# Will this change to a Trainium2 kernel pass its check?

The kernel runs 3 model parts in a row (wan, longf, mobilellm) on the 8 cores of one Trainium2 chip. It is written with Tile and Bass and kept as a source tree under src/, which a build step joins into one file. The check builds it, runs it in the instruction-level simulator with the race detector on, and compares the outputs with a reference. The source before the change passes.

## The change

~~~diff
--- a/src/common/arena.py
+++ b/src/common/arena.py
@@ -2,24 +2,31 @@
 ARENA_BYTES = 206 * 1024
 RING_SLOTS, SLOT_BYTES = 18, 6144
 PAD = 64
+FAR = 5
 def round_up(n):
     return (n + PAD - 1) // PAD * PAD
 def plan(rows, stages, base):
     at = {s: i for i, s in enumerate(stages)}
-    todo = sorted(rows, key=lambda r: (at[r[3]] - at[r[4]], -nbytes(r[1], r[2])))
+    size_of = lambda r: round_up(nbytes(r[1], r[2]))
+    life = lambda r: at[r[4]] - at[r[3]] + 1
+    todo = sorted(rows, key=lambda r: (life(r) < len(stages), -life(r) * size_of(r), r[0]))
     placed, out = [], {}
     for name, shape, dtype, first, last in todo:
         lo, hi, size = at[first], at[last], round_up(nbytes(shape, dtype))
         assert lo <= hi and name not in out, name
-        taken = sorted((o, o + s) for o, s, a, b in placed if a <= hi and b >= lo)
-        offset = 0
-        for a, b in taken:
-            if a - offset >= size:
-                break
-            offset = max(offset, b)
-        assert offset + size <= base, f"{name}: {offset + size} bytes at {first}..{last}, of {base}"
-        placed.append((offset, size, lo, hi))
-        out[name] = (offset, shape, dtype)
+        best = None
+        for offset in sorted({0, *(o + s for o, s, _, _ in placed), *(o - size for o, _, _, _ in placed)}):
+            if offset < 0 or offset + size > base:
+                continue
+            gap = FAR
+            for o, s, a, b in placed:
+                if o < offset + size and offset < o + s:
+                    gap = min(gap, a - hi if a > hi else lo - b)
+            if gap > 0 and (best is None or gap > best[0]):
+                best = (gap, offset)
+        assert best, f"{name}: no {size} bytes at {first}..{last}"
+        placed.append((best[1], size, lo, hi))
+        out[name] = (best[1], shape, dtype)
     return out
 class Arena:
     def __init__(self, ctx, nc, rows, stages):
--- a/src/common/base.py
+++ b/src/common/base.py
@@ -16,7 +16,7 @@
 class Kit:
     def __init__(self, tc, ins, outs):
         self.tc, self.nc, self.ins, self.outs = tc, tc.nc, ins, outs
-        self.sb, self.stream, self.ranks = None, None, None
+        self.sb, self.stream, self.turn = None, None, 0
     def bank(self, b):
         return self.ps[b // 2][:, (b % 2) * 512:(b % 2) * 512 + 512]
     def pair(self, p):
--- a/src/common/exchange.py
+++ b/src/common/exchange.py
@@ -1,21 +1,24 @@
 from concourse.libnrt import CoreAddress
 from concourse.replica_groups import get_dma_mask_from_physical, get_hbm_peer, logical_to_physical_core_id
 from src.common.base import CORES, GROUPS, POOL, SP
+STREAMS = 3
+def broadcast(kit, dst, src, **word):
+    kit.turn += 1
+    with kit.tc.collective(replica_groups=GROUPS, shared_outs=[dst], sems=1, stream=f"chip{kit.turn % STREAMS}") as cc:
+        inc = cc.remote_dma_broadcast_einops(dst, src, remote_sem=cc.sems[0], **word)
+        cc.wait_inc(cc.sems[0], inc, acquire=[dst])
 def gather(kit, dst, src, pattern):
-    with kit.tc.collective(replica_groups=GROUPS, shared_outs=[dst], sems=1) as cc:
-        inc = cc.remote_dma_broadcast_einops(dst, src, remote_sem=cc.sems[0], repeat=pattern)
-        cc.wait_inc(cc.sems[0], inc, acquire=[dst])
+    broadcast(kit, dst, src, repeat=pattern)
 def scatter(kit, dst, src, pattern):
-    with kit.tc.collective(replica_groups=GROUPS, shared_outs=[dst], sems=1) as cc:
-        inc = cc.remote_dma_broadcast_einops(dst, src, remote_sem=cc.sems[0], rearrange=pattern)
-        cc.wait_inc(cc.sems[0], inc, acquire=[dst])
+    broadcast(kit, dst, src, rearrange=pattern)
 def swap(kit, pairs):
-    with kit.tc.collective(replica_groups=GROUPS, shared_outs=[dst for dst, _ in pairs], sems=1, alternate_barrier_sems=True) as cc:
+    outs = [dst for dst, _ in pairs]
+    with kit.tc.collective(replica_groups=GROUPS, shared_outs=outs, sems=1, alternate_barrier_sems=True, stream="pair") as cc:
         for arm in kit.tc.SwitchCoreId([POOL], n=128):
             peer = get_hbm_peer(arm.pa)
             for dst, src in pairs:
                 cc.remote_dma(dst, src, remote_sem=cc.sems[0], pid=peer.peer_pid, routing_id=peer.peer_routing_id, dma_engine_mask=peer.peer_dma_mask)
-        cc.wait_inc(cc.sems[0], 16 * len(pairs), acquire=[dst for dst, _ in pairs])
+        cc.wait_inc(cc.sems[0], 16 * len(pairs), acquire=outs)
 def to_rank0(arm):
     zero = logical_to_physical_core_id(arm.logical - arm.logical % CORES, arm.node_id_4)
     where = CoreAddress.from_physical(zero)
@@ -23,16 +26,15 @@
 def arrivals_at_rank0():
     masks = [get_dma_mask_from_physical(logical_to_physical_core_id(r, 0), logical_to_physical_core_id(0, 0)) for r in range(1, CORES)]
     return sum(bin(m).count("1") for m in masks)
-def collect(kit, pairs):
-    outs = [every for every, _ in pairs]
-    with kit.tc.collective(replica_groups=GROUPS, shared_outs=outs, sems=1, alternate_barrier_sems=True) as cc:
+def collect(kit, whole, parts):
+    with kit.tc.collective(replica_groups=GROUPS, shared_outs=[whole], sems=1, alternate_barrier_sems=True, stream="rank0") as cc:
         for arm in kit.tc.SwitchCoreId([POOL], n=128):
             me = arm.logical % CORES
-            for every, own in pairs if me else ():
-                cc.remote_dma(every[:, me], own, remote_sem=cc.sems[0], **to_rank0(arm))
+            for dst, src in parts(me) if me else ():
+                cc.remote_dma(dst, src, remote_sem=cc.sems[0], **to_rank0(arm))
             if not me:
                 cc.wait_entry_barrier(synchronizes=[])
-                cc.wait_inc(cc.sems[0], arrivals_at_rank0() * len(pairs), acquire=outs)
+                cc.wait_inc(cc.sems[0], arrivals_at_rank0() * len(parts(1)), acquire=[whole])
 def on_rank0(kit, body):
     for arm in kit.tc.SwitchCoreId([SP], n=128):
         if arm.logical % CORES == 0:
--- a/src/longf/config.py
+++ b/src/longf/config.py
@@ -15,7 +15,7 @@
     ("l_stat", [128, 32], F32, "l_qkv", "m_o"), ("l_mix", [128, T], BF, "l_attn", "l_o"), ("l_mix_all", [128, 8, OWN], BF, "l_attn", "l_o"),
     ("l_z", [OWN, D], F32, "l_o", "l_down"), ("l_x1", [OWN, D], F32, "l_o", "l_down"), ("l_x1b", [OWN, D], BF, "l_o", "l_o"),
     ("l_x1t", [128, KT, OWN], BF, "l_o", "l_up"), ("l_hid", [128, HT, OWN], BF, "l_up", "l_down"),
-    ("y1", [OWN, D], BF, "l_down", "m_o"), ("y1_all", [OWN, 8, D], BF, "l_down", "m_o"), ("l_sq", [OWN, D], BF, "l_down", "l_down"),
+    ("y1", [OWN, D], BF, "l_down", "m_o"), ("l_sq", [OWN, D], BF, "l_down", "l_down"),
 ]
 def loads(kit):
     ins, pid, out = kit.ins, kit.pid_sp, []
--- a/src/longf/rows.py
+++ b/src/longf/rows.py
@@ -106,8 +106,6 @@
         s.finish(dve, sb["y1"], sb["l_z"], sb["l_x1"], sb["l_gm"], sb["l_bm"], sb["l_stat"], sb["m_y"], kit.ps[0])
         s.finish(act, sb["l_sq"], sb["eps5"], sb["eps6"], sb["y1"])
         s.finish(pe, sb["l_hid"], sb["ident"], sb["ones_sq"], sb["l_brow"], sb["m_y"])
-def store(engine, kit):
-    out = kit.outs[1][:, :].rearrange("(r u) d -> u r d", u=OWN)
-    engine.dma_start(out=out[:, 1:8, :], in_=kit.sb["y1_all"][:, 1:8, :])
-    engine.dma_start(out=out[:, 0, :], in_=kit.sb["y1"][:])
+def rows_of(whole, y1, r):
+    return [(whole[OWN * r:OWN * (r + 1), :], y1[:])]
 
--- a/src/schedule.py
+++ b/src/schedule.py
@@ -8,7 +8,7 @@
 from src.longf import attention as l_attention, config as longf, enter as l_enter, rows as l_rows
 from src.mobilellm import attention as m_attention, config as mobilellm, enter as m_enter, rows as m_rows
 from src.wan import attention as w_attention, bias as w_bias, config as wan, cross, cross_output, ffn, memkv, mod, norm, output, qkv, query
-from src.wan.tokens import own, store_all
+from src.wan.tokens import own, rows_of
 FIRST, LAST = wan.STAGES[0], mobilellm.STAGES[-1]
 GROUPS_OF_LOADS = ("load_a", "load_x0", "load_x1", "load_b", "load_c", "load_d", "load_e", "load_f", "load_g", "load_h")
 def join_loads(first, second, third):
@@ -38,7 +38,6 @@
     consts.build(kit)
     mod.first(kit)
     nc.scalar.preload_act_table_set(EXP_SET)
-    memkv.keys(kit)
     norm.run(kit)
     norm.rope_tables(kit)
     qkv.keys(kit)
@@ -66,31 +65,39 @@
     nc, sb = kit.nc, kit.sb
     nc.scalar.preload_act_table_set(EXP_SET)
     l_attention.project(kit)
-    collect(kit, [(sb[f"y0_all_{h}"][:], sb[f"y0_{h}"][:]) for h in ("lo", "hi")])
+    halves = [sb["y0_lo"], sb["y0_hi"]]
+    y0 = nc.dram_tensor("y0_whole", list(kit.outs[0].shape), wan.BF)
+    collect(kit, y0[:, :], lambda r: rows_of(y0, halves, r))
     l_attention.attend(kit)
     with section(kit, "mobilellm loads") as s:
         m_enter.load(kit, s, nc.scalar)
     l_rows.output(kit)
-    on_rank0(kit, lambda engine: store_all(engine, kit.outs[0], [(sb[f"y0_all_{h}"], sb[f"y0_{h}"]) for h in ("lo", "hi")]))
+    store_whole(kit, 0, y0, rows_of(y0, halves, 0))
     m_enter.tables(kit)
     l_rows.up(kit)
     m_enter.fold_attention(kit)
     l_rows.down(kit)
     m_enter.spread(kit)
+    m_enter.fold_hidden(kit)
 def mobilellm_layer(kit):
     nc, sb = kit.nc, kit.sb
     nc.scalar.preload_act_table_set(EXP_SET)
-    collect(kit, [(sb["y1_all"][:], sb["y1"][:])])
     m_attention.project(kit)
-    m_enter.fold_hidden(kit)
+    y1 = nc.dram_tensor("y1_whole", list(kit.outs[1].shape), wan.BF)
+    collect(kit, y1[:, :], lambda r: l_rows.rows_of(y1, sb["y1"], r))
     m_attention.attend(kit)
-    on_rank0(kit, lambda engine: l_rows.store(engine, kit))
     m_rows.output(kit)
+    store_whole(kit, 1, y1, l_rows.rows_of(y1, sb["y1"], 0))
     m_rows.up(kit)
     m_rows.down(kit)
     m_rows.total(kit)
-    collect(kit, [(sb["y2_all"][:], sb["y2"][:])])
+    every = sb["y2_all"]
+    collect(kit, every[:], lambda r: [(every[:, r, :], sb["y2"][:])])
     on_rank0(kit, lambda engine: m_rows.store(engine, kit))
+def store_whole(kit, i, whole, own_rows):
+    for dst, src in own_rows:
+        kit.nc.sync.dma_start(out=dst, in_=src)
+    on_rank0(kit, lambda engine: engine.dma_start(out=kit.outs[i][:, :], in_=whole[:, :]))
 def run(tc, ins, outs):
     kit = Kit(tc, ins, outs)
     nc = kit.nc
--- a/src/wan/config.py
+++ b/src/wan/config.py
@@ -13,7 +13,7 @@
     **{f"wan_w_{n}": (None, GROUPED) for n in ("q", "k", "v", "ck", "cv")},
     **{f"wan_{n}": (GROUPED,) for n in ("b_q", "b_k", "b_v", "b_ck", "b_cv", "g_qn", "g_kn", "g_ckn")},
 }
-STAGES = ["w_mod", "w_mem", "w_ln", "w_qkv", "w_attn", "w_mix", "w_o", "w_cq", "w_cross", "w_co", "w_up", "w_down", "w_out"]
+STAGES = ["w_mod", "w_ln", "w_qkv", "w_attn", "w_mix", "w_o", "w_cq", "w_cross", "w_co", "w_up", "w_down", "w_out"]
 BUFFERS = [
     ("cond_rows", [12, 128], BF, "w_mod", "w_mod"), ("cond", [128, 12], BF, "w_mod", "w_attn"),
     ("vec_rows", [90, 128], BF, "w_mod", "w_mod"), ("vecs", [128, 90], F32, "w_mod", "w_up"),
@@ -21,18 +21,18 @@
     ("late", [128, 10], F32, "w_qkv", "w_qkv"), ("late_row", [10, 128], F32, "w_qkv", "w_attn"), ("late_rows", [80, 128], F32, "w_qkv", "w_mix"),
     ("gate_rows", [12, 2, 128], BF, "w_mix", "w_o"),
     ("mod", [128, 72], F32, "w_mod", "w_co"),
-    ("mem", [128, D], BF, "w_mod", "w_mem"), ("mem_t", [128, KT, 128], BF, "w_mem", "w_qkv"),
-    ("mk", [128, G], BF, "w_mem", "w_qkv"), ("memkv", [128, 6, 128], BF, "w_qkv", "w_attn"),
+    ("mem", [128, D], BF, "w_mod", "w_ln"), ("mem_t", [128, KT, 128], BF, "w_ln", "w_qkv"),
+    ("mk", [128, G], BF, "w_ln", "w_qkv"), ("memkv", [128, 6, 128], BF, "w_qkv", "w_attn"),
     ("memkv_all", [128, 8, 6, 128], BF, "w_qkv", "w_cross"),
     ("brow", [128, D], BF, "w_qkv", "w_down"), ("brow_g", [128, 768], BF, "w_mod", "w_qkv"),
-    ("g_q", [128, G], BF, "w_mod", "w_qkv"), ("g_k", [128, G], BF, "w_mod", "w_qkv"), ("g_ck", [128, G], BF, "w_mod", "w_mem"),
+    ("g_q", [128, G], BF, "w_mod", "w_qkv"), ("g_k", [128, G], BF, "w_mod", "w_qkv"), ("g_ck", [128, G], BF, "w_mod", "w_ln"),
     ("g_cq", [128, D], BF, "w_qkv", "w_cq"),
     ("x_half", [128, TILES, D], BF, "w_mod", "w_ln"), ("ln_stat", [128, 84], F32, "w_ln", "w_ln"), ("h_t", [128, KT, 512], BF, "w_ln", "w_qkv"),
     ("cos", [128, TILES, 64], BF, "w_mod", "w_ln"), ("sin", [128, TILES, 64], BF, "w_mod", "w_ln"),
     ("cos2", [128, TILES, 64, 2], BF, "w_ln", "w_qkv"), ("sin2", [128, TILES, 64, 2], BF, "w_ln", "w_qkv"),
     ("raw", [128, 2, TILES, G], BF, "w_qkv", "w_qkv"), ("rope_a", [128, 2, G], BF, "w_qkv", "w_qkv"), ("rope_b", [128, 2, G], BF, "w_qkv", "w_qkv"),
-    ("rot", [128, 2, TILES, G], BF, "w_qkv", "w_qkv"), ("square", [128, 512], BF, "w_mem", "w_cq"),
-    ("ssq", [128, 5], F32, "w_mem", "w_qkv"), ("sum_row", [5, 128], F32, "w_qkv", "w_qkv"), ("sum_rows", [40, 128], F32, "w_qkv", "w_qkv"),
+    ("rot", [128, 2, TILES, G], BF, "w_qkv", "w_qkv"), ("square", [128, 512], BF, "w_ln", "w_cq"),
+    ("ssq", [128, 5], F32, "w_ln", "w_qkv"), ("sum_row", [5, 128], F32, "w_qkv", "w_qkv"), ("sum_rows", [40, 128], F32, "w_qkv", "w_qkv"),
     ("rstd", [128, 5], F32, "w_qkv", "w_qkv"), ("rstd_q", [128, 4], F32, "w_attn", "w_attn"), ("stat", [128, 64], F32, "w_cross", "w_co"),
     ("diag4", [128, 4, 128], BF, "w_qkv", "w_cross"), ("diag_m", [128, 128], BF, "w_qkv", "w_qkv"),
     ("k_own", [128, HEADS, 512], BF, "w_qkv", "w_attn"), ("k_oth", [128, HEADS, 512], BF, "w_qkv", "w_attn"),
@@ -49,7 +49,7 @@
     ("x2_h", [128, D], BF, "w_co", "w_co"), ("h2", [128, KT, 128], BF, "w_co", "w_up"), ("h2_oth", [128, KT, 128], BF, "w_co", "w_up"),
     ("hid", [128, HT, 256], BF, "w_up", "w_down"), ("x2g", [128, HALF], F32, "w_down", "w_down"),
     *((f"part{i}{o}", [128, HALF], BF, "w_down", "w_down") for i in range(2) for o in ("", "_oth")),
-    *((f"y0_{h}", [128, HALF], BF, "w_down", "l_o") for h in ("lo", "hi")), *((f"y0_all_{h}", [128, 8, HALF], BF, "w_down", "l_o") for h in ("lo", "hi")),
+    *((f"y0_{h}", [128, HALF], BF, "w_down", "l_o") for h in ("lo", "hi")),
 ]
 def loads(kit):
     ins, pid, out = kit.ins, kit.pid_sp, []
--- a/src/wan/memkv.py
+++ b/src/wan/memkv.py
@@ -1,6 +1,5 @@
 from src.common.base import ACT, ALU
 from src.common.exchange import gather
-from src.common.lines import section
 from src.wan import config as C
 from src.wan.bias import bias_row
 def project(kit, s, name, psum):
@@ -11,27 +10,29 @@
             last = kit.nc.tensor.matmul(psum, lhsT=kit.sb["mem_t"][:, 6 * i + k, :], rhs=w[:, k, :], start=False, stop=i == 1 and k == 5)
         s.pe.did(last)
         s.drop(f"w_{name}{i}")
-def keys(kit):
+def turn_memory(kit, s):
     nc, sb = kit.nc, kit.sb
-    with section(kit, "wan memory keys") as s:
-        for q in range(3):
-            p = kit.bank16(q)
-            for j in range(4):
-                k = 4 * q + j
-                last = nc.tensor.transpose(p[:, j * 128:(j + 1) * 128], sb["mem"][:, k * 128:(k + 1) * 128], sb["ident"][:])
-            s.pe.did(last)
-            s.act.after(s.pe)
-            s.act.did(nc.scalar.activation(sb["mem_t"][:, 4 * q:4 * q + 4, :], p[:, 0:512].rearrange("p (a b) -> p a b", a=4), ACT.Copy))
-        s.pe.after(s.act)
-        p = kit.bank(3)[:, 0:C.G]
-        project(kit, s, "ck", p)
-        s.act.after(s.pe)
-        s.act.did(nc.scalar.activation(sb["square"][:, 0:C.G], p, ACT.Square, accum_out=sb["ssq"][:, 4:5]))
-        s.dve.after(s.act)
-        s.dve.did(nc.vector.tensor_tensor(out=sb["mk"][:], in0=p, in1=sb["g_ck"][:], op=ALU.mult))
-        s.finish(s.pe, sb["mem"], sb["mem_t"], sb["ident"], sb["ones_sq"], sb["brow_g"])
-        s.finish(s.act, sb["square"], sb["ssq"], kit.ps[0])
-        s.finish(s.dve, sb["mk"], sb["g_ck"], kit.ps[1])
+    for q in range(3):
+        p = kit.bank16(4 + q)
+        for j in range(4):
+            k = 4 * q + j
+            last = nc.tensor.transpose(p[:, j * 128:(j + 1) * 128], sb["mem"][:, k * 128:(k + 1) * 128], sb["ident"][:])
+        s.act.after(s.pe, s.pe.did(last))
+        s.act.did(nc.scalar.activation(sb["mem_t"][:, 4 * q:4 * q + 4, :], p[:, 0:512].rearrange("p (a b) -> p a b", a=4), ACT.Copy))
+    s.finish(s.pe, sb["mem"])
+    s.finish(s.act, kit.ps[2], kit.ps[3], sb["mem_t"])
+def keys(kit, s, psum):
+    nc, sb = kit.nc, kit.sb
+    s.pe.after(s.act)
+    project(kit, s, "ck", psum)
+    s.act.after(s.pe)
+    n = s.act.did(nc.scalar.activation(sb["square"][:, 0:C.G], psum, ACT.Square, accum_out=sb["ssq"][:, 4:5]))
+    s.finish(s.act, sb["square"], sb["ssq"])
+    def gain():
+        s.dve.after(s.act, n)
+        s.dve.did(nc.vector.tensor_tensor(out=sb["mk"][:], in0=psum, in1=sb["g_ck"][:], op=ALU.mult))
+        s.finish(s.dve, sb["mk"], sb["g_ck"], kit.ps[3])
+    return gain
 def values(kit, s, psum):
     project(kit, s, "cv", psum)
     s.act.after(s.pe)
--- a/src/wan/norm.py
+++ b/src/wan/norm.py
@@ -1,7 +1,7 @@
 from src.common.base import ACT, ALU
 from src.common.lines import section
 from src.common.norms import moments, normalize, rsqrt, stats
-from src.wan import config as C
+from src.wan import config as C, memkv
 from src.wan.mod import apply_first
 from src.wan.tokens import half
 def load(kit, s, piece):
@@ -48,9 +48,11 @@
         measure(0)
         a0 = act.n
         measure(1)
+        a1 = act.n
+        memkv.turn_memory(kit, s)
         divide(0, a0)
-        divide(1, act.n)
-        ready = apply_first(kit, s, kit.bank(4)[:, 0:24])
+        divide(1, a1)
+        ready = apply_first(kit, s, kit.bank(7)[:, 0:24])
         act.after(dve, ready)
         pe.after(dve, normal[1])
         for k in range(4):
@@ -63,8 +65,10 @@
                 turn(0, k + 4)
             if k == 5:
                 measure(3)
+                a3 = act.n
+        gain = memkv.keys(kit, s, kit.bank(7)[:, 0:C.G])
         divide(2, a2)
-        divide(3, act.n)
+        divide(3, a3)
         pe.after(dve, normal[3])
         for k in range(C.KT):
             turn(1, k)
@@ -72,7 +76,8 @@
                 modulate(1, k - 3)
         for k in range(C.KT - 3, C.KT):
             modulate(1, k)
-        s.finish(pe, sb["x_half"], sb["ident"], sb["ident_f"], sb["mod_a_rows"])
+        gain()
+        s.finish(pe, sb["x_half"], sb["ident"], sb["ident_f"], sb["mod_a_rows"], sb["ones_sq"], sb["brow_g"], sb["mem_t"])
         s.finish(dve, sb["h_t"], sb["mod"], sb["vecs"], kit.ps[0], kit.ps[1], kit.ps[2])
         s.finish(act, sb["h_t"], sb["ln_stat"], sb["eps6"], kit.ps[1], kit.ps[0])
 def rope_tables(kit):
--- a/src/wan/tokens.py
+++ b/src/wan/tokens.py
@@ -14,13 +14,13 @@
         (dst[64 * t + at:64 * t + at + n, :], src[ds(pid * (2 * n) + lo + n * t, n), :])
         for at, n, lo, _ in PARTS for t in range(2)
     ]
-def store_all(engine, dst, halves):
-    for at, n, lo, hi in PARTS:
-        view = dst[lo:hi, :].rearrange("(r a j) d -> a j r d", a=2, j=n)
+def rows_of(whole, halves, r):
+    out = []
+    for at, n, lo, _ in PARTS:
         for t in range(2):
-            rows = slice(64 * t + at, 64 * t + at + n)
-            for half, (every, own) in enumerate(halves):
-                cols = slice(half * every.shape[2], (half + 1) * every.shape[2])
-                engine.dma_start(out=view[t, :, 1:8, cols], in_=every[rows, 1:8, :])
-                engine.dma_start(out=view[t, :, 0, cols], in_=own[rows, :])
+            first = lo + 2 * n * r + n * t
+            for i, half in enumerate(halves):
+                cols = slice(i * half.shape[1], (i + 1) * half.shape[1])
+                out.append((whole[first:first + n, cols], half[64 * t + at:64 * t + at + n, :]))
+    return out
 
~~~

## Review

The diff moves the memory keys into the norm section of src/wan/norm.py and moves the modulation operand from bank 4 to bank 7. Which banks, engine orders and waits does that section have in lines 1 to 80 before the change?

~~~text
$ cat -n src/wan/norm.py | sed -n '1,80p'
1	from src.common.base import ACT, ALU
2	from src.common.lines import section
3	from src.common.norms import moments, normalize, rsqrt, stats
4	from src.wan import config as C
5	from src.wan.mod import apply_first
6	from src.wan.tokens import half
7	def load(kit, s, piece):
8	    x = kit.sb["x_half"]
9	    s.load(f"load_x{piece}", x, half(x, kit.ins["wan_x"], kit.pid_act % 2, slice(2 * piece, 2 * piece + 2)), kit.nc.scalar)
10	def load_rope(kit, s):
11	    for name in ("cos", "sin"):
12	        s.load("load_d", kit.sb[name], half(kit.sb[name], kit.ins[f"wan_{name}"], kit.pid_sp % 2))
13	def run(kit):
14	    nc, sb = kit.nc, kit.sb
15	    with section(kit, "wan first norm") as s:
16	        pe, dve, act = s.pe, s.dve, s.act
17	        st = [sb["ln_stat"][:, 21 * i:21 * i + 21] for i in range(C.TILES)]
18	        normal, turned, emptied = {}, {}, {}
19	        def measure(i):
20	            for c in range(3):
21	                stats(s, sb["x_half"][:, i, :], st[i], c, 3)
22	            moments(s, st[i], 3)
23	            act.after(dve)
24	            rsqrt(s, st[i][:, 20:21], st[i][:, 19:20], "eps6")
25	        def divide(i, n):
26	            dve.after(act, n)
27	            x = sb["x_half"][:, i, :]
28	            normal[i] = normalize(s, x, x, st[i][:, 18:19], st[i][:, 20:21])
29	        def turn(b, k):
30	            j = 12 * b + k
31	            p = kit.bank16(j % 4)[:, 0:256]
32	            if j >= 4:
33	                pe.after(*emptied[j - 4])
34	            for a in range(2):
35	                i = 2 * b + a
36	                last = nc.tensor.transpose(p[:, a * 128:(a + 1) * 128], sb["x_half"][:, i, k * 128:(k + 1) * 128], sb["ident"][:])
37	            turned[j] = pe.did(last)
38	        def modulate(b, k):
39	            j = 12 * b + k
40	            p, out = kit.bank16(j % 4)[:, 0:256], sb["h_t"][:, k, 256 * b:256 * b + 256]
41	            scale, shift = sb["mod"][:, 12 + k:13 + k], sb["mod"][:, k:k + 1]
42	            if k % 2:
43	                dve.after(pe, turned[j])
44	                emptied[j] = (dve, dve.did(nc.vector.tensor_scalar(out=out, in0=p, scalar1=scale, scalar2=shift, op0=ALU.mult, op1=ALU.add)))
45	            else:
46	                act.after(pe, turned[j])
47	                emptied[j] = (act, act.did(nc.scalar.activation(out, p, ACT.Identity, scale=scale, bias=shift)))
48	        measure(0)
49	        a0 = act.n
50	        measure(1)
51	        divide(0, a0)
52	        divide(1, act.n)
53	        ready = apply_first(kit, s, kit.bank(4)[:, 0:24])
54	        act.after(dve, ready)
55	        pe.after(dve, normal[1])
56	        for k in range(4):
57	            turn(0, k)
58	        measure(2)
59	        a2 = act.n
60	        for k in range(C.KT):
61	            modulate(0, k)
62	            if k + 4 < C.KT:
63	                turn(0, k + 4)
64	            if k == 5:
65	                measure(3)
66	        divide(2, a2)
67	        divide(3, act.n)
68	        pe.after(dve, normal[3])
69	        for k in range(C.KT):
70	            turn(1, k)
71	            if k >= 3:
72	                modulate(1, k - 3)
73	        for k in range(C.KT - 3, C.KT):
74	            modulate(1, k)
75	        s.finish(pe, sb["x_half"], sb["ident"], sb["ident_f"], sb["mod_a_rows"])
76	        s.finish(dve, sb["h_t"], sb["mod"], sb["vecs"], kit.ps[0], kit.ps[1], kit.ps[2])
77	        s.finish(act, sb["h_t"], sb["ln_stat"], sb["eps6"], kit.ps[1], kit.ps[0])
78	def rope_tables(kit):
79	    nc, sb = kit.nc, kit.sb
80	    with section(kit, "wan rotary tables") as s:
~~~

Lines 31, 40 and 53 show transposes in banks 0 to 3 and apply_first on bank 4, which the diff turns into bank 7, also given to memkv.keys. Line 5 imports apply_first from src/wan/mod.py: which engines write, read and finish that bank there, and with which waits?

~~~text
$ cat -n src/wan/mod.py | sed -n '1,80p'
1	from src.common.base import ACT, ALU, BF
2	from src.common.exchange import gather
3	from src.common.lines import section
4	from src.wan import config as C
5	def load(kit, s):
6	    sb, ins, act = kit.sb, kit.ins, kit.nc.scalar
7	    s.load("load_a", sb["cond_rows"], [(sb["cond_rows"][:], ins["wan_cond"][:, :].rearrange("o (a b) -> (o a) b", b=128))], act)
8	    rows, blocks = sb["vec_rows"], lambda x: x.rearrange("(a b) -> a b", b=128)
9	    s.load("load_a", rows, [
10	        (rows[0:72, :], blocks(ins["wan_b_mod"][:])), (rows[72:89, :], blocks(ins["wan_b_up"][0:2176])),
11	        (rows[89:90, :], blocks(ins["wan_b_up"][2112:2240])),
12	    ], act)
13	def columns(kit, s, names, per, blocks, psum):
14	    views = [s.weights(n) for n in names]
15	    for b in range(blocks):
16	        for k in range(C.KT):
17	            w = views[k // per][:, k % per, b * 128:(b + 1) * 128]
18	            last = kit.nc.tensor.matmul(psum[:, b:b + 1], lhsT=w, rhs=kit.sb["cond"][:, k:k + 1], start=k == 0, stop=k == C.KT - 1)
19	    s.pe.did(last)
20	    for n in names:
21	        s.drop(n)
22	def first(kit):
23	    nc, sb = kit.nc, kit.sb
24	    with section(kit, "wan modulation a") as s:
25	        pe, dve, act = s.pe, s.dve, s.act
26	        cond, vecs, cols, rows = kit.bank16(7)[:, 0:12], kit.bank16(6)[:, 0:90], kit.bank(5)[:, 0:3], kit.bank(4)[0:3, 0:128]
27	        pe.did(nc.tensor.transpose(cond, sb["cond_rows"][:, :], sb["ident"][0:12, 0:12]))
28	        act.after(pe)
29	        act.did(nc.scalar.activation(sb["cond"][:], cond, ACT.Silu))
30	        pe.did(nc.tensor.transpose(vecs, sb["vec_rows"][:, :], sb["ident"][0:90, 0:90]))
31	        dve.after(pe)
32	        dve.did(nc.vector.tensor_copy(sb["vecs"][:], vecs))
33	        s.finish(dve, sb["vecs"])
34	        pe.after(act)
35	        columns(kit, s, ["w_mod_a0", "w_mod_a1"], 6, 3, cols)
36	        dve.after(pe)
37	        dve.did(nc.vector.tensor_copy(sb["mod_a"][:], cols))
38	        pe.after(dve)
39	        pe.did(nc.tensor.transpose(rows, sb["mod_a"][:], sb["ident_f"][:]))
40	        dve.after(pe)
41	        dve.did(nc.vector.tensor_copy(sb["mod_a_row"][:], rows))
42	        s.finish(dve, sb["mod_a"], sb["mod_a_row"], kit.ps[3], kit.ps[2])
43	        s.finish(pe, sb["cond_rows"], sb["vec_rows"], sb["cond"], sb["ident"], sb["ident_f"])
44	    gather(kit, sb["mod_a_rows"][:], sb["mod_a_row"][:], "R p f -> S (R p) f")
45	def apply_first(kit, s, psum):
46	    nc, sb = kit.nc, kit.sb
47	    s.pe.did(nc.tensor.transpose(psum, sb["mod_a_rows"][:], sb["ident_f"][0:24, 0:24]))
48	    s.dve.after(s.pe)
49	    s.dve.did(nc.vector.tensor_tensor(out=sb["mod"][:, 0:24], in0=psum, in1=sb["vecs"][:, 0:24], op=ALU.add))
50	    s.dve.after(s.dve)
51	    return s.dve.did(nc.vector.tensor_scalar(out=sb["mod"][:, 12:24], in0=sb["mod"][:, 12:24], scalar1=1.0, scalar2=None, op0=ALU.add))
52	def second(kit, s, psum):
53	    columns(kit, s, ["w_mod_b0", "w_mod_b1", "w_mod_b2"], 4, 6, psum)
54	    s.dve.after(s.pe)
55	    return s.dve.did(kit.nc.vector.tensor_copy(kit.sb["late"][:, 4:10], psum))
56	def spread(kit):
57	    nc, sb = kit.nc, kit.sb
58	    with section(kit, "wan modulation spread") as s:
59	        pe, dve = s.pe, s.dve
60	        psum = kit.bank(7)[:, 0:80]
61	        pe.did(nc.tensor.transpose(psum, sb["late_rows"][:], sb["ident_f"][0:80, 0:80]))
62	        dve.after(pe)
63	        by_core = lambda x, n: x.rearrange("p (r b) -> p r b", b=n)
64	        dve.did(nc.vector.tensor_tensor(out=by_core(sb["mod"][:, 24:72], 6), in0=by_core(psum, 10)[:, :, 4:10], in1=by_core(sb["vecs"][:, 24:72], 6), op=ALU.add))
65	        pe.after(dve)
66	        for a, at in enumerate((24, 60)):
67	            p = kit.bank(6 - a)[0:12, 0:128]
68	            pe.did(nc.tensor.transpose(p, sb["mod"][:, at:at + 12], sb["ident_f"][:]))
69	            dve.after(pe)
70	            dve.did(nc.vector.tensor_copy(sb["gate_rows"][:, a, :], p))
71	        dve.did(nc.vector.tensor_scalar(out=sb["mod"][:, 48:60], in0=sb["mod"][:, 48:60], scalar1=1.0, scalar2=None, op0=ALU.add))
72	        s.finish(dve, sb["mod"], sb["gate_rows"], sb["vecs"], kit.ps[2], kit.ps[3])
73	        s.finish(pe, sb["ident_f"], sb["late_rows"])
74	    line = nc.dram_tensor("wan_gates", [2, C.D], BF)
75	    nc.scalar.dma_start(out=line[:, :].rearrange("a (b f) -> b a f", f=128), in_=sb["gate_rows"][:])
76	    for a, name in enumerate(("gate2", "gate5")):
77	        nc.scalar.dma_start(out=sb[name][:], in_=line[a, :].partition_broadcast(128))
~~~

Independently of apply_first, the new code calls s.pe.did, s.act.after(s.pe, value) and s.finish on the object of the section imported at line 2 of src/wan/norm.py. What do after, did, finish and drop do in src/common/lines.py?

~~~text
$ cat -n src/common/lines.py | sed -n '1,80p'
1	from contextlib import contextmanager
2	class Line:
3	    def __init__(self, engine, sem):
4	        self.engine, self.sem, self.n = engine, sem, 0
5	    def did(self, inst, by=1):
6	        inst.then_inc(self.sem, by)
7	        self.n += by
8	        return self.n
9	    def after(self, line, n=None):
10	        self.engine.wait_ge(line.sem, line.n if n is None else n)
11	class Section:
12	    def __init__(self, kit):
13	        nc, sem = kit.nc, kit.sems
14	        self.kit, self.done, self.loaded, self.read, self.groups = kit, {}, {}, {}, {}
15	        self.pe, self.dve, self.act = Line(nc.tensor, sem["pe"]), Line(nc.vector, sem["dve"]), Line(nc.scalar, sem["act"])
16	        self.pool, self.sp = Line(nc.gpsimd, sem["pool"]), Line(nc.sync, sem["sp"])
17	    def finish(self, line, *tensors, n=None):
18	        self.done.setdefault((line.sem, line.n if n is None else n), []).extend(t[:] for t in tensors)
19	    def load(self, group, tensor, parts, engine=None):
20	        engine = engine or self.kit.nc.sync
21	        sem = self.kit.sems[group]
22	        entry = self.groups.setdefault(group, [sem, 0, []])
23	        for dst, src in parts:
24	            engine.dma_start(out=dst, in_=src).then_inc(sem, 16)
25	            entry[1] += 16
26	        entry[2].append(tensor)
27	    def weights(self, name, line=None):
28	        stream = self.kit.stream
29	        slot = stream.slot(name)
30	        if slot in self.loaded:
31	            (line or self.pe).engine.wait_ge(stream.sems[slot], self.loaded[slot])
32	        return stream.get(name)
33	    def drop(self, name, line=None, n=None):
34	        stream, line = self.kit.stream, line or self.pe
35	        n = line.n if n is None else n
36	        slot = stream.slot(name)
37	        self.read[slot] = (line, n)
38	        self.sp.after(line, n)
39	        count = stream.release_into(name, self.loaded.get(slot, 0))
40	        if count:
41	            self.loaded[slot] = count
42	    def prefetch(self, count):
43	        stream = self.kit.stream
44	        for _ in range(count):
45	            slot, n = stream.start_into()
46	            self.loaded[slot] = n
47	    def keep(self, *names):
48	        stream = self.kit.stream
49	        for name in names:
50	            self.read[stream.slot(name)] = (self.pe, self.pe.n)
51	    def close(self):
52	        stream = self.kit.stream
53	        for slot, (line, n) in self.read.items():
54	            if slot not in self.loaded:
55	                self.finish(line, stream.slots[slot], n=n)
56	        for line in (self.pe, self.dve, self.act, self.pool, self.sp):
57	            if line.n:
58	                self.done.setdefault((line.sem, line.n), [])
59	        for sem, n, tensors in self.groups.values():
60	            self.done.setdefault((sem, n), []).extend(t[:] for t in tensors)
61	        for slot, n in self.loaded.items():
62	            self.done.setdefault((stream.sems[slot], n), []).append(stream.slots[slot][:])
63	@contextmanager
64	def section(kit, name):
65	    s = Section(kit)
66	    with kit.tc.tile_critical(name=name, done=s.done):
67	        yield s
68	        s.close()
~~~

Lines 9 and 10 of lines.py and lines 47 to 51 of mod.py: with the diff, apply_first reads bank 7 on DVE at line 49, a step before ready, and PE later waits for emptied[1], which lies after it, before keys would write the bank. Which stage order runs fold_hidden and the collects in src/schedule.py?

~~~text
$ cat -n src/schedule.py | sed -n '1,80p'
1	from contextlib import ExitStack
2	from src.common import consts
3	from src.common.arena import RING_SLOTS, Arena
4	from src.common.base import EXP_SET, Kit
5	from src.common.exchange import collect, on_rank0
6	from src.common.lines import section
7	from src.common.stream import Stream
8	from src.longf import attention as l_attention, config as longf, enter as l_enter, rows as l_rows
9	from src.mobilellm import attention as m_attention, config as mobilellm, enter as m_enter, rows as m_rows
10	from src.wan import attention as w_attention, bias as w_bias, config as wan, cross, cross_output, ffn, memkv, mod, norm, output, qkv, query
11	from src.wan.tokens import own, store_all
12	FIRST, LAST = wan.STAGES[0], mobilellm.STAGES[-1]
13	GROUPS_OF_LOADS = ("load_a", "load_x0", "load_x1", "load_b", "load_c", "load_d", "load_e", "load_f", "load_g", "load_h")
14	def join_loads(first, second, third):
15	    at = [load.name for load in second].index("l_down0")
16	    return first + second[:at] + third[:1] + second[at:] + third[1:]
17	def begin(kit):
18	    sb = kit.sb
19	    with section(kit, "loads") as s:
20	        s.prefetch(2)
21	        mod.load(kit, s)
22	        norm.load(kit, s, 0)
23	        norm.load(kit, s, 1)
24	        s.load("load_b", sb["mem"], [(sb["mem"][:], kit.ins["wan_mem"][:, :])], kit.nc.scalar)
25	        s.prefetch(2)
26	        w_bias.load(kit, s)
27	        consts.load(kit, s)
28	        s.prefetch(2)
29	        norm.load_rope(kit, s)
30	        s.prefetch(RING_SLOTS - 6)
31	def late_loads(kit):
32	    with section(kit, "late loads") as s:
33	        w_bias.load_late(kit, s, kit.nc.scalar)
34	        s.load("load_e", kit.sb["x_own"], own(kit.sb["x_own"], kit.ins["wan_x"], kit.pid_act), kit.nc.scalar)
35	def wan_layer(kit):
36	    nc = kit.nc
37	    begin(kit)
38	    consts.build(kit)
39	    mod.first(kit)
40	    nc.scalar.preload_act_table_set(EXP_SET)
41	    memkv.keys(kit)
42	    norm.run(kit)
43	    norm.rope_tables(kit)
44	    qkv.keys(kit)
45	    qkv.values(kit)
46	    qkv.turned_keys(kit)
47	    late_loads(kit)
48	    qkv.queries(kit)
49	    memkv.share(kit)
50	    w_attention.run(kit)
51	    mod.spread(kit)
52	    output.run(kit)
53	    query.run(kit)
54	    cross.run(kit)
55	    cross_output.run(kit)
56	    with section(kit, "longf loads") as s:
57	        l_enter.load(kit, s, nc.scalar)
58	    ffn.up(kit)
59	    ffn.send(kit, 0)
60	    ffn.keep_own(kit, 0)
61	    l_enter.vectors(kit)
62	    l_enter.hand_over(kit)
63	    ffn.send(kit, 1)
64	    ffn.keep_own(kit, 1)
65	def longf_layer(kit):
66	    nc, sb = kit.nc, kit.sb
67	    nc.scalar.preload_act_table_set(EXP_SET)
68	    l_attention.project(kit)
69	    collect(kit, [(sb[f"y0_all_{h}"][:], sb[f"y0_{h}"][:]) for h in ("lo", "hi")])
70	    l_attention.attend(kit)
71	    with section(kit, "mobilellm loads") as s:
72	        m_enter.load(kit, s, nc.scalar)
73	    l_rows.output(kit)
74	    on_rank0(kit, lambda engine: store_all(engine, kit.outs[0], [(sb[f"y0_all_{h}"], sb[f"y0_{h}"]) for h in ("lo", "hi")]))
75	    m_enter.tables(kit)
76	    l_rows.up(kit)
77	    m_enter.fold_attention(kit)
78	    l_rows.down(kit)
79	    m_enter.spread(kit)
80	def mobilellm_layer(kit):
~~~

The earlier lines do not show how the tiles get their addresses; the diff rewrites plan in src/common/arena.py. How does the Arena class place tiles, and does Tile see the overlap of two rows with disjoint stages?

~~~text
$ cat -n src/common/arena.py | sed -n '1,80p'
1	from src.common.base import BF, F32, U8, nbytes
2	ARENA_BYTES = 206 * 1024
3	RING_SLOTS, SLOT_BYTES = 18, 6144
4	PAD = 64
5	def round_up(n):
6	    return (n + PAD - 1) // PAD * PAD
7	def plan(rows, stages, base):
8	    at = {s: i for i, s in enumerate(stages)}
9	    todo = sorted(rows, key=lambda r: (at[r[3]] - at[r[4]], -nbytes(r[1], r[2])))
10	    placed, out = [], {}
11	    for name, shape, dtype, first, last in todo:
12	        lo, hi, size = at[first], at[last], round_up(nbytes(shape, dtype))
13	        assert lo <= hi and name not in out, name
14	        taken = sorted((o, o + s) for o, s, a, b in placed if a <= hi and b >= lo)
15	        offset = 0
16	        for a, b in taken:
17	            if a - offset >= size:
18	                break
19	            offset = max(offset, b)
20	        assert offset + size <= base, f"{name}: {offset + size} bytes at {first}..{last}, of {base}"
21	        placed.append((offset, size, lo, hi))
22	        out[name] = (offset, shape, dtype)
23	    return out
24	class Arena:
25	    def __init__(self, ctx, nc, rows, stages):
26	        region = ctx.enter_context(nc.sbuf_tensor("arena", [128, ARENA_BYTES], U8))
27	        base = nc.lookup_mloc(region).addr
28	        self.ring = [
29	            nc.alloc_sbuf_tensor_at(f"ring{i}", [128, SLOT_BYTES // 2], BF, offset=base + i * SLOT_BYTES)
30	            for i in range(RING_SLOTS)
31	        ]
32	        above = base + RING_SLOTS * SLOT_BYTES
33	        self.of = {
34	            name: nc.alloc_sbuf_tensor_at(name, list(shape), dtype, offset=above + offset)
35	            for name, (offset, shape, dtype) in plan(rows, stages, ARENA_BYTES - RING_SLOTS * SLOT_BYTES).items()
36	        }
37	        self.ps = [ctx.enter_context(nc.psum_tensor(f"ps{i}", [128, 1024], F32)) for i in range(4)]
38	    def __getitem__(self, name):
39	        return self.of[name]
~~~

The diff adds stream= to tc.collective in src/common/exchange.py, and the earlier lines do not show its meaning. Where do the library and its stubs treat stream, alternate_barrier_sems and the entry barrier of a collective?

~~~text
$ grep -rnE 'alternate_barrier_sems|def collective|stream=|stream:|def wait_entry_barrier|def remote_dma' lib/concourse
(library or docs, not printed)
~~~

src/common/arena.py places rows by declared stage and gives a reused byte range to rows with disjoint stages; the library grep pointed to bass.py 1303 and 1458 for barrier sets. fold_hidden moves earlier: which tiles does it use, with which declared stages, and how do y1, y0_lo, store and dram tiles appear across src?

~~~text
$ grep -rnE '"m_[a-z0-9_]+", \[|"y[12]|def (fold_hidden|spread|tables|fold_attention|load|project|attend|output)|^STAGES|PARTS =|^    \([0-9]+, [0-9]|OWN =|dram_tensor|CORES|GROUPS =' src/mobilellm
src/mobilellm/config.py:7:STAGES = ["m_in", "m_qkv", "m_attn", "m_o", "m_up", "m_down", "m_out"]
src/mobilellm/config.py:9:    ("m_wqkv", [128, KT, 320], BF, "l_up", "m_qkv"), ("m_wffn", [128, KT, 768], BF, "l_out", "m_up"),
src/mobilellm/config.py:10:    ("m_cos", [128, 4, 32], BF, "l_o", "l_up"), ("m_sin", [128, 4, 32], BF, "l_o", "l_up"),
src/mobilellm/config.py:11:    ("m_cos2", [128, 4, 64], BF, "l_up", "m_qkv"), ("m_sin2", [128, 4, 64], BF, "l_up", "m_qkv"),
src/mobilellm/config.py:12:    ("m_y", [OWN, 768], BF, "l_down", "l_down"), ("m_ys", [128, 6, OWN], BF, "l_down", "m_in"), ("m_yt", [128, 8, 6, OWN], BF, "l_down", "m_qkv"),
src/mobilellm/config.py:13:    ("m_xt", [128, 6, 8, OWN], BF, "m_qkv", "m_qkv"),
src/mobilellm/config.py:14:    ("m_ra", [128, 2, 256], BF, "m_qkv", "m_qkv"), ("m_rb", [128, 2, 256], BF, "m_qkv", "m_qkv"), ("m_rot", [128, 4, 6, 64], BF, "m_qkv", "m_qkv"),
src/mobilellm/config.py:15:    ("m_qa", [128, T], BF, "m_qkv", "m_attn"), ("m_qb", [64, T], BF, "m_qkv", "m_attn"), ("m_k", [128, T], BF, "m_qkv", "m_attn"),
src/mobilellm/config.py:16:    ("m_v", [128, 4, 64], BF, "m_qkv", "m_attn"),
src/mobilellm/config.py:17:    ("m_mix", [128, 2, 640], BF, "l_up", "m_o"), ("m_mix_all", [128, 2, 8, OWN], BF, "m_attn", "m_o"),
src/mobilellm/config.py:18:    ("m_x1", [OWN, D], F32, "m_o", "m_out"), ("m_sq", [OWN, D], BF, "m_o", "m_o"), ("m_h", [OWN, D], BF, "m_o", "m_o"), ("m_hs", [128, KT, OWN], BF, "m_o", "m_up"),
src/mobilellm/config.py:19:    ("m_ht", [128, 8, KT, OWN], BF, "m_o", "m_up"), ("m_sg", [128, 3, T], BF, "m_up", "m_up"), ("m_hid", [128, 3, T], BF, "m_up", "m_down"),
src/mobilellm/config.py:21:    ("y2", [OWN, D], BF, "m_out", "m_out"), ("y2_all", [OWN, 8, D], BF, "m_out", "m_out"),
src/mobilellm/config.py:23:def loads(kit):
src/mobilellm/config.py:31:    def output(r):
src/mobilellm/rows.py:9:def output(kit):
src/mobilellm/rows.py:27:            act.after(dve, dve.did(nc.vector.tensor_tensor(out=sb["m_x1"][:, cut(c)], in0=banks[c], in1=sb["y1"][:, cut(c % 2)], op=ALU.add)))
src/mobilellm/rows.py:36:        s.finish(dve, sb["m_x1"], sb["y1"], sb["l_stat"], sb["m_h"], kit.ps[0], kit.ps[1])
src/mobilellm/rows.py:104:            dve.did(nc.vector.tensor_tensor(out=sb["y2"][:, cut(c)], in0=p, in1=sb["m_x1"][:, cut(c)], op=ALU.add))
src/mobilellm/rows.py:106:        s.finish(dve, sb["y2"], sb["m_x1"], kit.ps[0], kit.ps[1])
src/mobilellm/rows.py:109:    out, every = kit.outs[2], kit.sb["y2_all"]
src/mobilellm/enter.py:5:def load(kit, s, engine):
src/mobilellm/enter.py:8:def tables(kit):
src/mobilellm/enter.py:17:def spread(kit):
src/mobilellm/enter.py:20:def fold_attention(kit):
src/mobilellm/enter.py:28:def fold_hidden(kit):
src/mobilellm/attention.py:20:def project(kit):
src/mobilellm/attention.py:76:def attend(kit):
~~~

The printed lines of the library grep gave no definition of the tc.collective stream. Which pages of docs explain streams, barrier semaphores and the order between collectives of different streams?

~~~text
$ grep -rnE 'stream|barrier set|alternate_barrier' docs
(library or docs, not printed)
~~~

The meaning of stream stays open. src/mobilellm/config.py lines 12 and 13 put m_yt at l_down to m_qkv and m_xt at m_qkv alone. Which tiles and banks does fold_hidden in enter.py write, and are they alive at l_down?

~~~text
$ cat -n src/mobilellm/enter.py | sed -n '1,50p'
1	from src.common.base import ALU
2	from src.common.exchange import gather
3	from src.common.lines import section
4	from src.mobilellm import config as C
5	def load(kit, s, engine):
6	    for name in ("cos", "sin"):
7	        s.load("load_h", kit.sb[f"m_{name}"], [(kit.sb[f"m_{name}"][:], kit.ins[f"mobilellm_{name}"][:, :].rearrange("(i p) d -> p i d", p=128))], engine)
8	def tables(kit):
9	    nc, sb = kit.nc, kit.sb
10	    with section(kit, "mobilellm tables") as s:
11	        for a in range(2):
12	            cut = slice(32 * a, 32 * a + 32)
13	            s.dve.did(nc.vector.tensor_copy(sb["m_cos2"][:, :, cut], sb["m_cos"][:]))
14	            s.dve.did(nc.vector.tensor_scalar(out=sb["m_sin2"][:, :, cut], in0=sb["m_sin"][:], scalar1=-1.0 if a == 0 else 1.0, scalar2=None, op0=ALU.mult))
15	        s.dve.did(nc.vector.memset(sb["m_mix"][:], 0.0))
16	        s.finish(s.dve, sb["m_cos"], sb["m_sin"], sb["m_cos2"], sb["m_sin2"], sb["m_mix"])
17	def spread(kit):
18	    flat = lambda x, dims: x[:].rearrange(f"{dims} f u -> {dims} (f u)")
19	    gather(kit, flat(kit.sb["m_yt"], "p r"), flat(kit.sb["m_ys"], "p"), "R p f -> S p R f")
20	def fold_attention(kit):
21	    sb = kit.sb
22	    with section(kit, "mobilellm gain a") as s:
23	        w = s.weights("m_qkv", s.dve)
24	        for k in range(C.KT):
25	            s.dve.did(kit.nc.vector.tensor_scalar(out=sb["m_wqkv"][:, k, :], in0=w[:, k, :], scalar1=sb["l_vecs"][:, 26 + k:27 + k], scalar2=None, op0=ALU.mult))
26	        s.drop("m_qkv", s.dve)
27	        s.finish(s.dve, sb["m_wqkv"], sb["l_vecs"])
28	def fold_hidden(kit):
29	    sb = kit.sb
30	    with section(kit, "mobilellm gain m") as s:
31	        for k in range(C.KT):
32	            if k % 3 == 0:
33	                w = s.weights(f"m_up{k // 3}", s.dve)
34	            s.dve.did(kit.nc.vector.tensor_scalar(out=sb["m_wffn"][:, k, :], in0=w[:, k % 3, :], scalar1=sb["l_vecs"][:, 35 + k:36 + k], scalar2=None, op0=ALU.mult))
35	        for i in range(3):
36	            s.drop(f"m_up{i}", s.dve)
37	        s.finish(s.dve, sb["m_wffn"], sb["l_vecs"])
~~~

The former library grep gave lines 1303 and 1458 of bass.py for the barrier sets, and its printed lines no definition of the stream of tc.collective. Which lines of tile.py and of the Tile stubs handle collective, shared_outs and its barrier keys?

~~~text
$ grep -rnE 'SETS_IN_TURN|shared_outs|[^_a-z]stream[^a-z_].*(collective|barrier|order|key)' lib/concourse/bass.py
(library or docs, not printed)
~~~

enter.py lines 28 to 37 show that fold_hidden reads l_vecs and writes m_wffn, declared from l_out, with no PSUM bank; bass.py shows only a barrier key table. Which stages, tile lives, PARTS rows, bank views and swap users do these names have over src?

~~~text
$ grep -rnE '^STAGES|^PARTS|^    \([0-9]+, [0-9]+, |"l_vecs", |"mod_a_rows", |"ones_sq", |"ident_?f?", \[|def bank16|ps\[b|y0_(lo|hi|\{h)|(gather|scatter|swap|collect|on_rank0)\(|"w_mem"|OWN, |T = ' src
src/wan/tokens.py:3:PARTS = ((0, URGENT, 384, 1024), (URGENT, LATE, 0, 384))
src/wan/config.py:7:HT = 18
src/wan/config.py:16:STAGES = ["w_mod", "w_mem", "w_ln", "w_qkv", "w_attn", "w_mix", "w_o", "w_cq", "w_cross", "w_co", "w_up", "w_down", "w_out"]
src/wan/config.py:20:    ("mod_a", [128, 3], F32, "w_mod", "w_mod"), ("mod_a_row", [3, 128], F32, "w_mod", "w_ln"), ("mod_a_rows", [24, 128], F32, "w_mod", "w_ln"),
src/wan/config.py:24:    ("mem", [128, D], BF, "w_mod", "w_mem"), ("mem_t", [128, KT, 128], BF, "w_mem", "w_qkv"),
src/wan/config.py:25:    ("mk", [128, G], BF, "w_mem", "w_qkv"), ("memkv", [128, 6, 128], BF, "w_qkv", "w_attn"),
src/wan/config.py:28:    ("g_q", [128, G], BF, "w_mod", "w_qkv"), ("g_k", [128, G], BF, "w_mod", "w_qkv"), ("g_ck", [128, G], BF, "w_mod", "w_mem"),
src/wan/config.py:34:    ("rot", [128, 2, TILES, G], BF, "w_qkv", "w_qkv"), ("square", [128, 512], BF, "w_mem", "w_cq"),
src/wan/config.py:35:    ("ssq", [128, 5], F32, "w_mem", "w_qkv"), ("sum_row", [5, 128], F32, "w_qkv", "w_qkv"), ("sum_rows", [40, 128], F32, "w_qkv", "w_qkv"),
src/wan/config.py:52:    *((f"y0_{h}", [128, HALF], BF, "w_down", "l_o") for h in ("lo", "hi")), *((f"y0_all_{h}", [128, 8, HALF], BF, "w_down", "l_o") for h in ("lo", "hi")),
src/wan/cross_output.py:45:    swap(kit, [(sb["h2_oth"][:], sb["h2"][:])])
src/wan/mod.py:44:    gather(kit, sb["mod_a_rows"][:], sb["mod_a_row"][:], "R p f -> S (R p) f")
src/wan/attention.py:36:        scatter(kit, sb[f"mix_all{h}"][:], sb[f"mix{h}"][:], "R p S j -> S p R j")
src/wan/ffn.py:66:    swap(kit, [(sb[f"part{half}_oth"][:], sb[f"part{half}"][:])])
src/wan/ffn.py:69:    y0 = sb["y0_hi" if half else "y0_lo"]
src/wan/memkv.py:48:    gather(kit, flat(kit.sb["memkv_all"], "p r"), flat(kit.sb["memkv"], "p"), "R p f -> S p R f")
src/wan/qkv.py:60:    gather(kit, sb["sum_rows"][:], sb["sum_row"][:], "R p f -> S (R p) f")
src/wan/qkv.py:101:    swap(kit, [(sb["k_oth"][:], sb["k_own"][:]), (sb["v_oth"][:], sb["v_own"][:])])
src/wan/qkv.py:125:    gather(kit, sb["late_rows"][:], sb["late_row"][:], "R p f -> S (R p) f")
src/mobilellm/config.py:3:T, D, HID, OWN, KT, FIRST = 512, 1152, 3072, 80, 9, 128
src/mobilellm/config.py:7:STAGES = ["m_in", "m_qkv", "m_attn", "m_o", "m_up", "m_down", "m_out"]
src/mobilellm/config.py:12:    ("m_y", [OWN, 768], BF, "l_down", "l_down"), ("m_ys", [128, 6, OWN], BF, "l_down", "m_in"), ("m_yt", [128, 8, 6, OWN], BF, "l_down", "m_qkv"),
src/mobilellm/config.py:18:    ("m_x1", [OWN, D], F32, "m_o", "m_out"), ("m_sq", [OWN, D], BF, "m_o", "m_o"), ("m_h", [OWN, D], BF, "m_o", "m_o"), ("m_hs", [128, KT, OWN], BF, "m_o", "m_up"),
src/mobilellm/config.py:21:    ("y2", [OWN, D], BF, "m_out", "m_out"), ("y2_all", [OWN, 8, D], BF, "m_out", "m_out"),
src/mobilellm/rows.py:5:from src.common.rows import OWN, turn_rows
src/mobilellm/rows.py:13:        banks, views, ends = [kit.bank(c)[0:OWN, 0:384] for c in range(3)], {}, [0, 0, 0]
src/mobilellm/rows.py:24:        st = sb["l_stat"][0:OWN, :]
src/mobilellm/rows.py:40:    gather(kit, flat(sb["m_ht"], "p r"), flat(sb["m_hs"], "p"), "R p f -> S p R f")
src/mobilellm/rows.py:90:        scatter(kit, sb[f"m_part_all{j}"][:], sb[f"m_part{j}"][:], "R p m (S u) -> S p R m u")
src/mobilellm/rows.py:96:            p = kit.bank(c)[0:OWN, 0:384]
src/mobilellm/enter.py:19:    gather(kit, flat(kit.sb["m_yt"], "p r"), flat(kit.sb["m_ys"], "p"), "R p f -> S p R f")
src/mobilellm/attention.py:84:    scatter(kit, sb["m_mix_all"][:], sb["m_mix"][:], "R p a (S u) -> S p a R u")
src/schedule.py:12:FIRST, LAST = wan.STAGES[0], mobilellm.STAGES[-1]
src/schedule.py:69:    collect(kit, [(sb[f"y0_all_{h}"][:], sb[f"y0_{h}"][:]) for h in ("lo", "hi")])
src/schedule.py:74:    on_rank0(kit, lambda engine: store_all(engine, kit.outs[0], [(sb[f"y0_all_{h}"], sb[f"y0_{h}"]) for h in ("lo", "hi")]))
src/schedule.py:83:    collect(kit, [(sb["y1_all"][:], sb["y1"][:])])
src/schedule.py:87:    on_rank0(kit, lambda engine: l_rows.store(engine, kit))
src/schedule.py:92:    collect(kit, [(sb["y2_all"][:], sb["y2"][:])])
src/schedule.py:93:    on_rank0(kit, lambda engine: m_rows.store(engine, kit))
src/common/base.py:9:EXP_SET = "natural_log_exp_and_others"
(74 lines in all)
~~~

The earlier lookup in bass.py gave lines 1767 and 1768, which go through a table of barrier semaphores whose keys hold a stream, not what remote_dma asks of a DRAM destination. Which lines of the collective part of Tile state rules for streams, DRAM destinations or increments per remote transfer?

~~~text
$ grep -rnE 'def (remote_dma|collective)\b|`stream`|stream (name|must|is|may|takes)|streams? .*(entry barrier|barrier)|barrier.* streams?|DRAM.*remote_dma|remote_dma.*DRAM' lib/concourse
(library or docs, not printed)
~~~

The last lines place mod_a_rows at w_mod to w_ln, show w_mem in src/wan/config.py alone among printed lines, and tile.py 619-624 gives collectives in different streams on the same groups separate barrier semaphores and tokens. They do not show STAGES of longf, the l_vecs row or rules for DRAM destinations; these stay open. Does the changed kernel pass the check?

## Verdict

1. The change moves the memory keys into the first norm, repacks the arena, collects y0 and y1 into DRAM, names collective streams and moves fold_hidden earlier.
2. Bank 7: apply_first (mod.py 47-51) transposes into it and DVE reads it at line 49, a step before ready; keys then accumulates there. In norm.py 32-33 and 42-44, turn(0,5) makes PE wait for emptied[1], a DVE step after ready, before keys. Closed.
3. turn_memory uses banks 4 to 6, the norm transposes 0 to 3. ACT's Square precedes gain through n, and the DVE finish of ps[3] after gain covers both readers. The new PE wait on ACT needs transposes already issued. Closed.
4. divide(1) and divide(3) wait for a1 and a3, taken right after their measures. Closed.
5. plan rejects a byte overlap of overlapping stages, since its gap is then at most 0. Whether all rows fit 206*1024 - 18*6144 = 100352 bytes was not computed. Open, likely fits.
6. fold_hidden writes m_wffn, declared from l_out, and uses no PSUM; the place of l_out, the life of l_vecs and the ring order were not read. Open, likely sound.
7. By tile.py 619-624, collectives in different streams on the same groups have separate barrier semaphores and tokens; the swap and collect calls set alternate_barrier_sems. The inner waits and DRAM destinations were not read. Open, likely sound.
8. The weightiest risk, bank 7, is closed, so a pass is most likely.

Forecast: passes.

## The check

~~~text
tile_stack_wan_longf_mobilellm.py: 33 modules, 1903 lines
Relative error of output 0 in the simulator: 2.558e-03
Relative error of output 1 in the simulator: 4.796e-03
Relative error of output 2 in the simulator: 6.058e-03
1 passed
~~~

## What the pass rests on

The changed kernel passed, with relative errors of 2.558e-03, 4.796e-03 and 6.058e-03. The diff puts the memory transposes in banks 4 to 6 and apply_first in bank 7, and mod.py line 47 transposes with no PE wait on ACT. Does this separation of banks guard ACT's last copy, so that moving the transposes one bank up fails the check?

The choice of banks guards ACT's reads. turn_memory copies its three transposed banks on ACT, and apply_first follows directly on PE, with a transpose that waits for no ACT step. With banks 5 to 7 the third memory transpose lies in bank 7, columns 0 to 511 in BF, and apply_first overwrites its first 24 F32 columns while ACT may still be copying them into mem_t. Nothing orders this write after that read, so the race detector should report a data race.

~~~diff
--- a/src/wan/memkv.py
+++ b/src/wan/memkv.py
@@ -13,7 +13,7 @@
 def turn_memory(kit, s):
     nc, sb = kit.nc, kit.sb
     for q in range(3):
-        p = kit.bank16(4 + q)
+        p = kit.bank16(5 + q)
         for j in range(4):
             k = 4 * q + j
             last = nc.tensor.transpose(p[:, j * 128:(j + 1) * 128], sb["mem"][:, k * 128:(k + 1) * 128], sb["ident"][:])
~~~

The check fails with a PsumBankConflict on PSUM bank 7, between the PE transpose at src/wan/mod.py line 47 and the ACT copy in turn_memory of src/wan/memkv.py.

~~~text
tile_stack_wan_longf_mobilellm.py: 33 modules, 1903 lines
E   concourse.bass_interp.WorkerRaceCondition: Worker process crashed during simulation: 1 (exit code 1), 2 (exit code 1), 3 (exit code 1), 4 (exit code 1), 5 (exit code 1), 6 (exit code 1), 7 (exit code 1), 8 (exit code 1)
E   Worker 1 raised bass_rust.PsumBankConflict: PSUM bank conflict (core 0): PE WRITE(ps3) and the earlier Activation READ(ps3) both use PSUM bank 7, partitions 0-31, and nothing orders them: the earlier instruction is Activation instruction #21 and engine PE is only synchronized with Activation instructions through #14. Two engines may not access one 2048-byte PSUM bank within the same 32-partition quadrant at the same time, reads included and whether or not their bytes overlap (here partitions 0-127 on Activation and 0-127 on PE): the bank is one single-ported RAM per partition and the hardware does not arbitrate. On trn2 the NEFF runs to completion and NRT reports TRAINIUM_NC_ERROR_TYPE_PSUM_COLLISION (NRT_EXEC_COMPLETED_WITH_ERR, code 1004), a colliding read can return corrupted data and a colliding Activation or DVE write is mostly dropped; measured for every pairing of a PE write, an Activation read or write and a DVE read or write in one block, clean across quadrants and across banks. Order the two with a semaphore wait, or put them on different banks. (neuron-cc's scheduler f
E   Prior Instruction I-485 : ACT Activation wait:S[pe]>=7 out=[dt.bfloat16@timed_kernel/mem_t_171_set+1024:[[1536, 128], [1, 512]]] in=[dt.bfloat16@ps3_set+1024:[[2048, 128], [1, 512]], 0, 1, 0] func=ActivationFunctionType.Copy  update:S[act]++1 layer=timed_kernel
E   Current Instruction I-490 :  PE Matmult wait:S[DMAHOSTGEN0_88]>=16 out=[dt.float32@ps3_set+512:[[1024, 128], [1, 24]]] in=[dt.float32@timed_kernel/ident_f_112_set:[[128, 24], [1, 24]], dt.float32@timed_kernel/mod_a_rows_242_set:[[128, 24], [1, 128]]] start_tensor_calc=True stop_tensor_calc=True is_transpose=True tile_size=(32, 128) tile_position=(0, 0)  update:S[pe]++1 layer=timed_kernel
E   Prior READ AP: PhysicalAccessPattern(ap=[[2048, 128], [1, 512]], offset=1024, dtype=dt.bfloat16, dynamic_ap_info=None, memref='ps3', memsetref='ps3_set', shape_register=None, bass_ap=None)
E   Current WRITE AP: PhysicalAccessPattern(ap=[[1024, 128], [1, 24]], offset=512, dtype=dt.float32, dynamic_ap_info=None, memref='ps3', memsetref='ps3_set', shape_register=None, bass_ap=None)
E   Prior Instruction Traceback:
E     File "test_sim_stack_wan_longf_mobilellm.py", line 1161, in test_tile_stack_wan_longf_mobilellm
E       _rtest()
E     File "test_sim_stack_wan_longf_mobilellm.py", line 867, in test_tile_stack_wan_longf_mobilellm
E       _ret = tile_stack_wan_longf_mobilellm_kernel(tc, ins, outs)
E     File "src/main.py:7, in tile_stack_wan_longf_mobilellm_kernel
E       schedule__run(tc, ins, outs)
E     File "src/schedule.py:111, in schedule__run
E       schedule__wan_layer(kit)
E     File "src/schedule.py:41, in schedule__wan_layer
E       wan_norm__run(kit)
E     File "src/wan/norm.py:52, in wan_norm__run
E       wan_memkv__turn_memory(kit, s)
E     File "src/wan/memkv.py:21, in wan_memkv__turn_memory
E       s.act.did(nc.scalar.activation(sb["mem_t"][:, 4 * q:4 * q + 4, :], p[:, 0:512].rearrange("p (a b) -> p a b", a=4), common_base__ACT.Copy))
E   Current Instruction Traceback:
E     File "test_sim_stack_wan_longf_mobilellm.py", line 1161, in test_tile_stack_wan_longf_mobilellm
E       _rtest()
E     File "test_sim_stack_wan_longf_mobilellm.py", line 867, in test_tile_stack_wan_longf_mobilellm
E       _ret = tile_stack_wan_longf_mobilellm_kernel(tc, ins, outs)
E     File "src/main.py:7, in tile_stack_wan_longf_mobilellm_kernel
E       schedule__run(tc, ins, outs)
E     File "src/schedule.py:111, in schedule__run
E       schedule__wan_layer(kit)
E     File "src/schedule.py:41, in schedule__wan_layer
E       wan_norm__run(kit)
E     File "src/wan/norm.py:55, in wan_norm__run
E       ready = wan_mod__apply_first(kit, s, kit.bank(7)[:, 0:24])
E     File "src/wan/mod.py:47, in wan_mod__apply_first
E       s.pe.did(nc.tensor.transpose(psum, sb["mod_a_rows"][:], sb["ident_f"][0:24, 0:24]))
E   (The other workers' errors are in this exception's `raised`, and on stderr.)
1 failed
~~~

## Why

In src/wan/norm.py the changed kernel calls memkv.turn_memory before apply_first. The ACT copies of turn_memory read PSUM banks 4 to 6, while the PE transpose at src/wan/mod.py line 47 writes bank 7, and the check passed. With the copies moved to banks 5 to 7, worker 1 raised PsumBankConflict on bank 7: PE was synchronized with ACT only through instruction #14, and the copy was #21. This isolates the bank choice alone; the arena, the streams, the DRAM collection and the earlier fold_hidden were tested only by the pass as a whole. In these runs, apply_first's transpose passed in a bank that no unordered ACT copy was reading, and failed in one that such a copy was reading.

Read before the verdict: src/wan/norm.py:1-80, src/wan/mod.py:1-80, src/common/lines.py:1-80, src/schedule.py:1-80, src/common/arena.py:1-80, src/mobilellm/enter.py:1-50.
